# Will this change to a Trainium2 kernel pass its check?

The kernel runs 3 model parts in a row (vith, stable3, phimoe) on the 8 cores of one Trainium2 chip. It is written with Tile and Bass and kept as a source tree under src/, which a build step joins into one file. The check builds it, runs it in the instruction-level simulator with the race detector on, and compares the outputs with a reference. The source before the change passes.

## The change

~~~diff
--- a/src/common/norm.py
+++ b/src/common/norm.py
@@ -1,4 +1,4 @@
-from src.common.types import FN, OP
+from src.common.types import EPS, OP
 def part(k, n, x, rows, width, quarters):
     w = width // 4
     for i in quarters:
@@ -23,14 +23,4 @@
     mv = k.t.mv[rows, n % 3]
     k.dve.wait_ge(k.s.n_rs, n + 1)
     k.dve.tensor_scalar(out, x, mv[:, 0:1], mv[:, 2:3], OP.subtract, OP.mult).then_inc(k.s.n_xn, 1)
-def shift(k, n):
-    s, mv = k.s, k.t.mv[:, n % 3]
-    k.pool.tensor_scalar(mv[:, 5:6], mv[:, 0:1], -1.0, None, OP.mult).then_inc(s.n_sh, 1)
-    k.pool.wait_ge(s.n_rs, n + 1)
-    k.pool.wait_ge(s.n_sh, 1)
-    k.pool.tensor_tensor(mv[:, 4:5], mv[:, 5:6], mv[:, 2:3], OP.mult).then_inc(s.n_sh, 1)
-def center_act(k, n, x, rows, out):
-    mv = k.t.mv[rows, n % 3]
-    k.act.wait_ge(k.s.n_sh, 2)
-    k.act.activation(out, x, FN.Identity, scale=mv[:, 2:3], bias=mv[:, 4:5]).then_inc(k.s.n_xn, 1)
 
--- a/src/common/sems.py
+++ b/src/common/sems.py
@@ -4,7 +4,7 @@
     "mark_v", "mark_f", "mark_s",
     "cst", "cst_d",
     "colf", "wsc", "wsv", "wup",
-    "n_st", "n_ag", "n_sd", "n_rs", "n_sh", "n_xn",
+    "n_st", "n_ag", "n_sd", "n_rs", "n_xn",
     "rv",
     "cb_a", "cb_d",
     "rp",
--- a/src/phimoe/experts.py
+++ b/src/phimoe/experts.py
@@ -55,7 +55,7 @@
         lo = c * 1024 + u * 512
         yield slot[:, u, :], T.back2[:, i * 128 : i * 128 + 128], T.yx2[:, lo : lo + 512], True, True
 def landed(k, eng, last):
-    for n in range(N[last] - 11, N[last] + 1):
+    for n in range(N[last] - 7, N[last] + 1):
         eng.wait_ge(k.s.ld[n % 16], 16 * (n // 16 + 1))
 def ring(k, q, a, d):
     s = k.s
--- a/src/phimoe/finish.py
+++ b/src/phimoe/finish.py
@@ -1,7 +1,8 @@
 from src.common.exchange import GAIN, push, to_first
 from src.common.types import OP
 from src.phimoe.config import ROWS
-def send_input(k):
+def send_input(k, after_a):
+    k.pool.wait_ge(k.s.a_free, after_a)
     for h in range(2):
         dst, src = k.t.res[:, :, h * 128 : h * 128 + 128], k.t.y1[ROWS, h * 1024 : h * 1024 + 1024]
         push(k, dst, src, k.s.r_res, k.s.t_y, rearrange="R (i p) (S n) -> S (R p) i n", sizes={"i": 2, "S": 8})
--- a/src/phimoe/norm.py
+++ b/src/phimoe/norm.py
@@ -4,16 +4,15 @@
 def give_credit(k, after_a):
     k.pool.wait_ge(k.s.a_full, after_a)
     credit(k, k.s.cr3)
-def part(k, n, quarters):
-    return norm.part(k, n, k.t.y1[ROWS, :2048], ROWS, 2048, quarters)
 def root(k, n, after_a):
-    k.dve.wait_ge(k.s.a_free, after_a)
-    norm.root(k, n, ROWS, part(k, n, range(2, 4)))
-    norm.shift(k, n)
+    for c in range(4):
+        k.dve.wait_ge(k.s.a_free, after_a[c // 2])
+        last = norm.part(k, n, k.t.y1[ROWS, :2048], ROWS, 2048, [c])
+    norm.root(k, n, ROWS, last)
 def send(k, n):
     for sem in (k.s.t_p1, k.s.t_p2):
-        k.act.wait_ge(sem, 2 * SENT)
-    norm.center_act(k, n, k.t.y1[ROWS, :2048], ROWS, k.t.h[ROWS, :])
+        k.dve.wait_ge(sem, 2 * SENT)
+    norm.center(k, n, k.t.y1[ROWS, :2048], ROWS, k.t.h[ROWS, :])
     k.pool.wait_ge(k.s.n_xn, n + 1)
     k.pool.wait_ge(k.s.cr3, GAIN)
     push(k, k.t.hall[:], k.t.h[ROWS, :], k.s.r_h, k.s.t_h, repeat="R (i p) n -> S (R p) i n", sizes={"i": 2})
--- a/src/stable3/finish.py
+++ b/src/stable3/finish.py
@@ -1,23 +1,21 @@
 from src.common.exchange import GAIN, credit, to_first
 from src.common.fold import chunk, sums
 from src.stable3.out_proj import arrived
-def fold_rows(k, h, n):
-    s, T, pe, rows = k.s, k.t, k.pe, slice(32, 64)
-    eng, copy, free, full, ring = ((k.dve, k.dve.tensor_copy, s.d_free, s.d_full, k.pd), (k.act, k.act.copy, s.a_free, s.a_full, k.pa))[h]
-    slot = ring[n % 2]
+def fold_rows(k, h, a):
+    s, T, pe, act, rows, slot = k.s, k.t, k.pe, k.act, slice(32, 64), k.pa[a % 2]
     for i in range(2):
         pe.wait_ge(arrived(k, i)[h], GAIN)
-    pe.wait_ge(free, max(n - 1, 0))
+    pe.wait_ge(s.a_free, max(a - 1, 0))
     sums(k, slot, T.inbox3, 1280 * h, 320, last=False)
     for c in range(4):
         op = pe.matmul(slot[chunk(c), 0, :320], T.eye[:96, rows], T.y0[:, 320 * c : 320 * c + 320], start=False, stop=True)
-    op.then_inc(full, 1)
-    eng.wait_ge(full, n + 1)
+    op.then_inc(s.a_full, 1)
+    act.wait_ge(s.a_full, a + 1)
     for c in range(4):
         lo = 1280 * h + 320 * c
-        op = copy(T.y1[rows, lo : lo + 320], slot[chunk(c), 0, :320])
-    op.then_inc(free, 1)
-    return n + 1
+        op = act.copy(T.y1[rows, lo : lo + 320], slot[chunk(c), 0, :320])
+    op.then_inc(s.a_free, 1)
+    return a + 1
 def fold_tile(k, i, a):
     s, T, pe, act, slot = k.s, k.t, k.pe, k.act, k.pa[a % 2]
     pe.wait_ge(s.a_free, max(a - 1, 0))
@@ -31,11 +29,11 @@
     act.wait_ge(s.a_full, a + 1)
     act.copy(T.y1b[:, i], slot[:, :, :320]).then_inc(s.a_free, 1)
     return a + 1
-def give_credit(k, after_a, after_d):
+def give_credit(k, after_a):
     k.pool.wait_ge(k.s.a_free, after_a)
-    k.pool.wait_ge(k.s.d_free, after_d)
     credit(k, k.s.cr2)
-def send_rows(k, y1):
+def send_rows(k, y1, after_a):
+    k.pool.wait_ge(k.s.a_free, after_a)
     dst = y1[:, :].rearrange("(i r p) n -> r i p n", i=2, r=8)
     for rank, send in to_first(k):
         send(dst[rank], k.t.y1[32:64, :], k.s.r_y10, k.s.t_y)
--- a/src/stable3/order.py
+++ b/src/stable3/order.py
@@ -8,11 +8,11 @@
 from src.stable3 import attend, finish, out_proj, qkv
 from src.vith import finish as vith_finish
 from src.vith import order as vith_order
-def chunk(k, i, c, a, d, held, ring):
-    n = out_proj.project(k, i, c, (a, d)[ring], held, ring)
-    a, d = (a, n) if ring else (n, d)
-    if c % 2:
-        out_proj.send(k, i, c // 2, a, d)
+def chunk(k, i, c, a, d, held):
+    if c % 2 == 0:
+        return out_proj.project(k, i, c, a, held), d
+    d = out_proj.project(k, i, c, d, held)
+    out_proj.send(k, i, c // 2, a, d)
     return a, d
 def scores(k, i, a, d, cols):
     for b in range(2):
@@ -26,47 +26,50 @@
     u = t + 1
     def also(place, a, d):
         return extra[place](a, d) if place in extra else (a, d)
-    a = rows = qkv.project(k, "qk", t, a)
+    a = qkv.project(k, "qk", t, a)
+    rows = a
+    a = qkv.project(k, "v", t, a)
     qkv.rotate(k, t, rows)
-    d = qkv.project(k, "v", t, d, by=k.dve)
-    a, d = also("v", a, d)
+    d = also("v", a, d)[1]
     qkv.project(k, "qk", u, a + 1, range(5))
     cols = qkv.columns(k, t, a)
     if t == 0:
         warm.table(k, FN.Exp)
     a = rows = qkv.project(k, "qk", u, a + 1, range(5, 10))
     a, d = also("qk", a, d)
-    qkv.rotate(k, u, rows)
     d = scored = scores(k, t, a, d, cols)
     a, d = also("scores", a, d)
-    qkv.project(k, "v", u, a + 1, range(7))
-    cols = qkv.columns(k, u, a)
+    qkv.project(k, "v", u, a, range(6))
+    qkv.rotate(k, u, rows)
     d = lifted = attend.lift_tile(k, t, d, scored)
-    a = qkv.project(k, "v", u, a + 1, range(7, 10))
+    a = qkv.project(k, "v", u, a, range(6, 10))
     if t == 2:
         phimoe_norm.give_credit(k, a)
         k.w3_read = a
     a, d = also("v_u", a, d)
     a = weighed = weights(k, t, a, lifted)
+    a = cols = qkv.columns(k, u, a)
     a, d = also("weights", a, d)
+    d = mixed = attend.values(k, t, d, weighed)
+    a, d = also("values", a, d)
     d = attend.row_max(k, u, 0, d, cols)
-    a, d = also("maxima", a, d)
+    a = flipped = out_proj.flip_mix(k, t, a, mixed)
     d = scored = attend.row_max(k, u, 1, d, cols)
-    d = mixed = attend.values(k, t, d, weighed)
+    a, d = also("mix", a, d)
+    a, d = chunk(k, t, 0, a, d, flipped)
     d = lifted = attend.lift_tile(k, u, d, scored)
-    a = flipped = out_proj.flip_mix(k, t, a, mixed)
     if t == 0:
         k.act.wait_ge(k.s.t_p0, 2 * SENT)
+    a, d = chunk(k, t, 1, a, d, flipped)
     a = weighed = weights(k, u, a, lifted)
-    for c, ring in enumerate((1, 1, 0)):
-        a, d = chunk(k, t, c, a, d, flipped, ring)
+    a, d = chunk(k, t, 2, a, d, flipped)
     d = mixed = attend.values(k, u, d, weighed)
-    a, d = chunk(k, t, 3, a, d, flipped, 0)
+    a, d = chunk(k, t, 3, a, d, flipped)
     a = flipped = out_proj.flip_mix(k, u, a, mixed)
     a, d = also("last", a, d)
     for c in range(4):
-        a, d = chunk(k, u, c, a, d, flipped, c % 2)
-        if t == 0 and c == 1:
+        a, d = chunk(k, u, c, a, d, flipped)
+        if t == 0 and c == 0:
             qkv.order_tokens(k, 1)
     return a, d
 def first(k, a, d, y0):
@@ -79,34 +82,30 @@
     def third_rows(a, d):
         return a, vith_order.fold(k, 2, d)
     phimoe_load.middle_b(k)
-    a, d = pair(k, 0, a, d, v=second_rows, weights=second_columns, last=third_rows)
+    a, d = pair(k, 0, a, d, v=second_rows, values=second_columns, last=third_rows)
     phimoe_load.late_b(k, d)
     phimoe_load.late_a0(k)
     vith_finish.send_rows(k, y0, (2, 0), d)
     return a, d
 def second(k, a, d, y1):
     rows = []
-    def fold_low(a, d):
-        d = finish.fold_rows(k, 0, d)
-        k.dve.wait_ge(k.s.d_free, d)
-        phimoe_norm.part(k, 9, range(2))
-        return a, d
-    def fold_high(a, d):
-        a = finish.fold_rows(k, 1, a)
+    def fold(a, d):
+        a = finish.fold_rows(k, len(rows), a)
         rows.append(a)
-        finish.give_credit(k, a, d)
-        phimoe_finish.send_input(k)
+        if len(rows) == 2:
+            finish.give_credit(k, a)
+            phimoe_finish.send_input(k, a)
         return a, d
     def rows_out(a, d):
-        finish.send_rows(k, y1)
+        finish.send_rows(k, y1, rows[1])
         return a, d
+    def backs(a, d):
+        return a, route.backs(k, d)
     def norm(a, d):
-        phimoe_norm.root(k, 9, rows[0])
+        phimoe_norm.root(k, 9, rows)
         return a, d
     def send(a, d):
         phimoe_norm.send(k, 9)
         return a, d
-    def backs(a, d):
-        return a, route.backs(k, d)
-    return pair(k, 2, a, d, v=fold_low, qk=fold_high, v_u=rows_out, weights=norm, maxima=send, last=backs)
+    return pair(k, 2, a, d, qk=fold, scores=fold, v_u=rows_out, weights=norm, values=send, last=backs)
 
--- a/src/stable3/out_proj.py
+++ b/src/stable3/out_proj.py
@@ -12,9 +12,9 @@
     k.act.wait_ge(s.a_full, a + 1)
     k.act.copy(T.mT3[:, i % 2], out).then_inc(s.a_free, 1)
     return a + 1
-def project(k, i, c, n, after_a, ring):
+def project(k, i, c, n, after_a):
     s, T, pe = k.s, k.t, k.pe
-    eng, free, full, ps = ((k.act, s.a_free, s.a_full, k.pa), (k.dve, s.d_free, s.d_full, k.pd))[ring]
+    eng, free, full, ps = ((k.act, s.a_free, s.a_full, k.pa), (k.dve, s.d_free, s.d_full, k.pd))[c % 2]
     ps, sent = ps[n % 2], (s.t_q0, s.t_q1)[i % 2]
     if c == 0:
         pe.wait_ge(s.a_free, after_a)
--- a/src/stable3/qkv.py
+++ b/src/stable3/qkv.py
@@ -23,14 +23,13 @@
     pool.memset(T.qk3[:, :, :HEADS, 80:82].bitcast(I32), 0)
     pool.memset(T.qk3[:, :, HEADS:, 80:82].bitcast(I32), ONE)
     pool.memset(T.qk3[:, :, :, 82:].bitcast(I32), 0).then_inc(k.s.cst_d, 1)
-def project(k, part, t, n, js=range(KT), by=None):
-    s, T, pe, act = k.s, k.t, k.pe, by or k.act
-    free, full, ring = (s.d_free, s.d_full, k.pd) if by else (s.a_free, s.a_full, k.pa)
-    slot, parts = ring[n % 2], {"qk": (0, 1), "v": (2,)}[part]
+def project(k, part, t, n, js=range(KT)):
+    s, T, pe, act = k.s, k.t, k.pe, k.act
+    slot, parts = k.pa[n % 2], {"qk": (0, 1), "v": (2,)}[part]
     if js[0] == 0:
         pe.wait_ge(s.hn, t + 1)
         pe.wait_ge(s.cb_d, 10)
-        pe.wait_ge(free, max(n - 1, 0))
+        pe.wait_ge(s.a_free, max(n - 1, 0))
     for j in js:
         tokens = T.hn[:, j, t * 128 : t * 128 + 128]
         for u, x in enumerate(parts):
@@ -39,12 +38,12 @@
         return n
     for u, x in enumerate(parts):
         op = pe.matmul(slot[:, u, :320], T.rows4[:], T.row3[:, :, x * 160 : x * 160 + 160], start=False, stop=True)
-    op.then_inc(full, 1)
+    op.then_inc(s.a_full, 1)
     act.wait_ge(s.cst_d, 3)
-    act.wait_ge(full, n + 1)
+    act.wait_ge(s.a_full, n + 1)
     heads = slot[:, : len(parts), :320].rearrange("p s (h e) -> p s h e", e=80)
     if part == "v":
-        (act.tensor_copy if by else act.copy)(T.v3[:, t, :, :80], heads[:, 0]).then_inc(free, 1)
+        act.copy(T.v3[:, t, :, :80], heads[:, 0]).then_inc(s.a_free, 1)
     else:
         act.wait_ge(s.rp, 2 * max(t - 1, 0))
         rot, rest = (x.rearrange("p (s h) e -> p s h e", s=2) for x in (T.rot[:, t % 2], T.qk3[:, t]))
~~~

## Review

The diff reorders the calls of pair in src/stable3/order.py, moves the hooks of second, and shortens the range in landed of src/phimoe/experts.py from twelve entries to eight. This look asks in what order the unchanged parts of pair and first put work on the a and d rings, and where w3_read is set.

~~~text
$ cat -n src/stable3/order.py | sed -n '1,80p'
1	from src.common import warm
2	from src.common.exchange import SENT
3	from src.common.types import FN
4	from src.phimoe import finish as phimoe_finish
5	from src.phimoe import load as phimoe_load
6	from src.phimoe import norm as phimoe_norm
7	from src.phimoe import route
8	from src.stable3 import attend, finish, out_proj, qkv
9	from src.vith import finish as vith_finish
10	from src.vith import order as vith_order
11	def chunk(k, i, c, a, d, held, ring):
12	    n = out_proj.project(k, i, c, (a, d)[ring], held, ring)
13	    a, d = (a, n) if ring else (n, d)
14	    if c % 2:
15	        out_proj.send(k, i, c // 2, a, d)
16	    return a, d
17	def scores(k, i, a, d, cols):
18	    for b in range(2):
19	        d = attend.row_max(k, i, b, d, cols)
20	    return d
21	def weights(k, i, a, lifted):
22	    for b in range(2):
23	        a = attend.weights(k, i, b, a, lifted)
24	    return a
25	def pair(k, t, a, d, **extra):
26	    u = t + 1
27	    def also(place, a, d):
28	        return extra[place](a, d) if place in extra else (a, d)
29	    a = rows = qkv.project(k, "qk", t, a)
30	    qkv.rotate(k, t, rows)
31	    d = qkv.project(k, "v", t, d, by=k.dve)
32	    a, d = also("v", a, d)
33	    qkv.project(k, "qk", u, a + 1, range(5))
34	    cols = qkv.columns(k, t, a)
35	    if t == 0:
36	        warm.table(k, FN.Exp)
37	    a = rows = qkv.project(k, "qk", u, a + 1, range(5, 10))
38	    a, d = also("qk", a, d)
39	    qkv.rotate(k, u, rows)
40	    d = scored = scores(k, t, a, d, cols)
41	    a, d = also("scores", a, d)
42	    qkv.project(k, "v", u, a + 1, range(7))
43	    cols = qkv.columns(k, u, a)
44	    d = lifted = attend.lift_tile(k, t, d, scored)
45	    a = qkv.project(k, "v", u, a + 1, range(7, 10))
46	    if t == 2:
47	        phimoe_norm.give_credit(k, a)
48	        k.w3_read = a
49	    a, d = also("v_u", a, d)
50	    a = weighed = weights(k, t, a, lifted)
51	    a, d = also("weights", a, d)
52	    d = attend.row_max(k, u, 0, d, cols)
53	    a, d = also("maxima", a, d)
54	    d = scored = attend.row_max(k, u, 1, d, cols)
55	    d = mixed = attend.values(k, t, d, weighed)
56	    d = lifted = attend.lift_tile(k, u, d, scored)
57	    a = flipped = out_proj.flip_mix(k, t, a, mixed)
58	    if t == 0:
59	        k.act.wait_ge(k.s.t_p0, 2 * SENT)
60	    a = weighed = weights(k, u, a, lifted)
61	    for c, ring in enumerate((1, 1, 0)):
62	        a, d = chunk(k, t, c, a, d, flipped, ring)
63	    d = mixed = attend.values(k, u, d, weighed)
64	    a, d = chunk(k, t, 3, a, d, flipped, 0)
65	    a = flipped = out_proj.flip_mix(k, u, a, mixed)
66	    a, d = also("last", a, d)
67	    for c in range(4):
68	        a, d = chunk(k, u, c, a, d, flipped, c % 2)
69	        if t == 0 and c == 1:
70	            qkv.order_tokens(k, 1)
71	    return a, d
72	def first(k, a, d, y0):
73	    def second_rows(a, d):
74	        d = vith_order.fold(k, 1, d)
75	        vith_finish.norm_group(k, 8, 1, d)
76	        return a, d
77	    def second_columns(a, d):
78	        return a, vith_finish.flip_group(k, 8, 1, d)
79	    def third_rows(a, d):
80	        return a, vith_order.fold(k, 2, d)
~~~

The printed order shows that w3_read is set to the ring count a after the v product of tile u when t is 2, in both versions; lines 81 on were not shown. From landed and w3_read in the diff, this look asks where landed is called, and where N, ld and w3_read are set and read.

~~~text
$ grep -rnE 'landed\(|\bN\[|N = |s\.ld\b|w3_read|late_b|late_a0|middle_b|a_read|def (late|middle|early)' src
src/stable3/order.py:48:        k.w3_read = a
src/stable3/order.py:81:    phimoe_load.middle_b(k)
src/stable3/order.py:83:    phimoe_load.late_b(k, d)
src/stable3/order.py:84:    phimoe_load.late_a0(k)
src/stable3/weights.py:9:            act.wait_ge(s.ld[N[n] % 16], 16 * (N[n] // 16 + 1))
src/stable3/weights.py:11:            dve.wait_ge(s.ld[N[n] % 16], 16 * (N[n] // 16 + 1))
src/stable3/weights.py:18:    n = N["b_s"]
src/stable3/weights.py:19:    k.dve.wait_ge(k.s.ld[n % 16], 16 * (n // 16 + 1))
src/stable3/weights.py:26:        pe.wait_ge(s.ld[N[n] % 16], 16 * (N[n] // 16 + 1))
src/stable3/out_proj.py:23:            pe.wait_ge(s.ld[N[w] % 16], 16 * (N[w] // 16 + 1))
src/stable3/load.py:10:def early(k):
src/stable3/load.py:15:def late(k, after_a):
src/stable3/qkv.py:16:        pool.wait_ge(k.s.ld[N[n] % 16], 16 * (N[n] // 16 + 1))
src/common/stream.py:6:N = {name: n for n, name in enumerate(ORDER)}
src/common/stream.py:8:    n, eng = N[name], eng or k.sp
src/common/stream.py:10:        eng.wait_ge(k.s.ld[(n - window) % 16], 16 * ((n - window) // 16 + 1))
src/common/stream.py:11:    eng.dma_start(out=dst, in_=src, **how).then_inc(k.s.ld[n % 16], 16)
src/common/exchange.py:3:GAIN = 16
src/common/kernel.py:10:    k.s.ld = [tc.alloc_semaphore(f"ld{i}") for i in range(16)]
src/vith/norm2.py:17:    pool.wait_ge(s.ld[N["b_down"] % 16], 16 * (N["b_down"] // 16 + 1))
src/vith/mlp.py:33:    pe.wait_ge(s.ld[N["w_down"] % 16], 16 * (N["w_down"] // 16 + 1))
src/vith/order.py:30:    prep.to_float(k, 0, 20, N["b_a"], 1)
src/vith/order.py:70:    prep.to_float(k, 20, 45, N["b_down"], 2)
src/vith/order.py:72:    prep.to_float(k, 45, 117, N["b_p"], 3)
src/vith/out_proj.py:9:        pool.wait_ge(s.ld[N[n] % 16], 16 * (N[n] // 16 + 1))
src/vith/out_proj.py:37:        pe.wait_ge(s.ld[N[w] % 16], 16 * (N[w] // 16 + 1))
src/vith/embed.py:8:        n = N[name]
src/vith/embed.py:9:        k.dve.wait_ge(k.s.ld[n % 16], 16 * (n // 16 + 1))
src/vith/prep.py:8:    for i in range(max(last - 15, 0), last + 1) if count > 1 else (N["g_a"], N["b_a"]):
src/vith/prep.py:9:        k.dve.wait_ge(k.s.ld[i % 16], 16 * (i // 16 + 1))
src/vith/prep.py:13:        eng.wait_ge(k.s.ld[N[f"w_{n}"] % 16], 16 * (N[f"w_{n}"] // 16 + 1))
src/vith/prep.py:23:    lo, n = COLS["b_a"][0], N["b_a"]
src/vith/prep.py:24:    k.dve.wait_ge(k.s.ld[n % 16], 16 * (n // 16 + 1))
src/vith/prep.py:31:        pe.wait_ge(s.ld[N[x] % 16], 16 * (N[x] // 16 + 1))
src/vith/prep.py:45:    pe.wait_ge(s.ld[N["w_up"] % 16], 16 * (N["w_up"] // 16 + 1))
src/phimoe/experts.py:57:def landed(k, eng, last):
src/phimoe/experts.py:58:    for n in range(N[last] - 11, N[last] + 1):
src/phimoe/experts.py:59:        eng.wait_ge(k.s.ld[n % 16], 16 * (n // 16 + 1))
src/phimoe/experts.py:79:    landed(k, pe, "up17")
src/phimoe/experts.py:103:    landed(k, k.pe, "dn13")
(49 lines in all)
~~~

Callers of landed are experts.py 79 for up17 and 103 for dn13, N is set in src/common/stream.py and ld is allocated in src/common/kernel.py; the 40 printed of 49 lines show the set of w3_read only. Following landed and N, this look asks where the order of loads in ORDER comes from.

~~~text
$ cat -n src/common/stream.py | sed -n '1,20p'
1	from src.phimoe import plan as phimoe
2	from src.stable3 import plan as stable3
3	from src.vith import plan as vith
4	ORDER = vith.FIRST + vith.SECOND + stable3.SMALL + phimoe.EARLY + vith.W_O + stable3.EARLY + vith.THIRD
5	ORDER += phimoe.FIRST + phimoe.MIDDLE + stable3.LATE + phimoe.MIDDLE_B + phimoe.LATE_B + phimoe.LATE_A0 + phimoe.LATE_A1
6	N = {name: n for n, name in enumerate(ORDER)}
7	def load(k, name, dst, src, window=16, eng=None, **how):
8	    n, eng = N[name], eng or k.sp
9	    if n >= window:
10	        eng.wait_ge(k.s.ld[(n - window) % 16], 16 * ((n - window) // 16 + 1))
11	    eng.dma_start(out=dst, in_=src, **how).then_inc(k.s.ld[n % 16], 16)
~~~

The order of loads comes from ORDER in src/common/stream.py, whose printed lines 6 to 11 number the names, wait a window back and count on ld. From the calls of landed at experts.py 79 and 103, this look asks which tiles the down pieces read behind that wait.

~~~text
$ cat -n src/phimoe/experts.py | sed -n '50,110p'
50	            w = T.w_dn_b[:, j, cols] if x and j < 3 else (T.w_dn_a0, T.w_dn_a1)[j // 2][:, j % 2, cols]
51	            yield slot[64 * x : 64 * x + 64, 0, :], T.hid4[:, j, 64 * x : 64 * x + 64], w, j == 0, j == 3
52	def back_pieces(k, slot, i, c):
53	    T = k.t
54	    for u in range(2):
55	        lo = c * 1024 + u * 512
56	        yield slot[:, u, :], T.back2[:, i * 128 : i * 128 + 128], T.yx2[:, lo : lo + 512], True, True
57	def landed(k, eng, last):
58	    for n in range(N[last] - 11, N[last] + 1):
59	        eng.wait_ge(k.s.ld[n % 16], 16 * (n // 16 + 1))
60	def ring(k, q, a, d):
61	    s = k.s
62	    return ((k.act, s.a_free, s.a_full, a, k.pa[a % 2]), (k.dve, s.d_free, s.d_full, d, k.pd[d % 2]))[q % 2]
63	def gather(k, a, d):
64	    s = k.s
65	    k.pe.wait_ge(s.r_h, GAIN)
66	    for q in range(4):
67	        eng, free, full, n, slot = ring(k, q, a, d)
68	        k.pe.wait_ge(free, max(n - 1, 0))
69	        multiply(k, gather_pieces(k, slot, q)).then_inc(full, 1)
70	        eng.wait_ge(full, n + 1)
71	        gathered(k, eng, slot, q).then_inc(free, 1)
72	        a, d = a + (q % 2 == 0), d + q % 2
73	    return a, d
74	def clear(k):
75	    k.dve.memset(k.t.hid_rows[:, UNITS:], 0.0)
76	    k.dve.memset(k.t.hid4[:64, 3, 64:], 0.0)
77	def gates(k, a, d):
78	    s, T, pe, act, slot = k.s, k.t, k.pe, k.act, k.pa[a % 2]
79	    landed(k, pe, "up17")
80	    for q, (free, n) in enumerate(((s.a_free, a - 1), (s.d_free, d - 1), (s.a_free, a), (s.d_free, d))):
81	        pe.wait_ge(free, n)
82	        op = multiply(k, unit_pieces(k, slot, "gate", range(4 * q, 4 * q + 4)))
83	    op.then_inc(s.a_full, 1)
84	    act.wait_ge(s.a_full, a + 1)
85	    act.activation(T.sg[:], slot[:, 0, :UNITS], FN.Silu).then_inc(s.a_free, 1)
86	    return a + 1
87	def hidden(k, d, after_a):
88	    s, T, pe, dve = k.s, k.t, k.pe, k.dve
89	    pe.wait_ge(s.d_free, max(d - 1, 0))
90	    multiply(k, unit_pieces(k, k.pd[d % 2], "up")).then_inc(s.d_full, 1)
91	    dve.wait_ge(s.a_free, after_a)
92	    dve.wait_ge(s.d_full, d + 1)
93	    dve.tensor_tensor(T.hid_rows[:, :UNITS], T.sg[:], k.pd[d % 2][:, 0, :UNITS], OP.mult).then_inc(s.d_free, 1)
94	    return d + 1
95	def units(k, d):
96	    s = k.s
97	    k.pe.wait_ge(s.d_free, d)
98	    flip_units(k, k.pd[d % 2]).then_inc(s.d_full, 1)
99	    k.dve.wait_ge(s.d_full, d + 1)
100	    flipped_units(k, k.dve.tensor_copy, k.pd[d % 2]).then_inc(s.d_free, 1)
101	    return d + 1
102	def down(k, a, d, send):
103	    landed(k, k.pe, "dn13")
104	    k.pe.wait_ge(k.s.d_free, d)
105	    for c in range(4):
106	        eng, free, full, n, slot = ring(k, c + 1, a, d)
107	        k.pe.wait_ge(free, max(n - 1, 0))
108	        multiply(k, down_pieces(k, slot, c)).then_inc(full, 1)
109	        eng.wait_ge(full, n + 1)
110	        out, gate = k.t.yx[:, c * 512 : c * 512 + 512], k.t.slot[:, 1:]
~~~

Down pieces read w_dn_b, w_dn_a0 and w_dn_a1, and gates and down wait for the last entries up to up17 and dn13 in ORDER, a concatenation of plan lists. From phimoe in stream.py line 1, this look asks which names stand in those lists, and whether src/phimoe/plan.py shows the memory of these tiles.

~~~text
$ cat -n src/phimoe/plan.py | sed -n '1,60p'
1	from concourse import mybir
2	from src.common.types import BF, F32
3	from src.phimoe.config import PIECES
4	TENSORS = {
5	    "gates": (8352, (128, 2, 2), BF, 0, 8),
6	    "gates_all": (8896, (128, 2, 16), BF, 0, 8),
7	    "chosen_all": (8960, (128, 2, 16), BF, 4, 8),
8	    "gates_f": (11808, (128, 4), F32, 4, 8),
9	    "chosen": (11840, (128, 4), F32, 4, 8),
10	    "chosen_b": (11872, (128, 4), BF, 4, 8),
11	    "count": (11904, (128, 1), mybir.dt.int32, 4, 8),
12	    "route": (11936, (128, 72), F32, 4, 8),
13	    "pick": (12224, (128, 2, 128), BF, 4, 8),
14	    "pick_g": (12736, (128, 2, 128), BF, 4, 8),
15	    "place_b": (13248, (128, 2, 16), BF, 4, 8),
16	    "slot": (13312, (128, 2), F32, 4, 9),
17	    "places": (14144, (16, 2, 128), BF, 4, 9),
18	    "w_gate0": (75776, (128, 16, 448), BF, 3, 8),
19	    "w_gate1": (90112, (128, 12, 448), BF, 3, 8),
20	    "w_gate1b": (100864, (128, 4, 448), BF, 4, 8),
21	    "w_upm": (104448, (128, 2, 16, 448), BF, 4, 8),
22	    "w_dn_b": (62720, (128, 3, 2048), BF, 7, 8),
23	    "w_dn_a0": (190336, (128, 2, 2048), BF, 7, 8),
24	    "w_dn_a1": (39936, (128, 2, 2048), BF, 8, 8),
25	    "h": (58624, (64, 2048), BF, 7, 7),
26	    "hall": (31744, (128, 2, 2048), BF, 8, 8),
27	    "hid_rows": (4768, (128, 512), BF, 8, 8),
28	    "sg": (48128, (128, 448), F32, 8, 8),
29	    "hid4": (29696, (128, 4, 128), BF, 8, 8),
30	    "hxT": (25600, (128, 16, 128), BF, 8, 8),
31	    "yx": (16384, (128, 2048), BF, 8, 9),
32	    "backs": (50944, (128, 8, 256), BF, 7, 9),
33	    "inbox4": (200576, (128, 2, 8, 128), BF, 8, 9),
34	    "res": (177152, (128, 2, 256), BF, 7, 9),
35	    "y2": (199552, (128, 2, 2, 128), BF, 8, 9),
36	    "part4": (133120, (128, 2, 2048), BF, 8, 9),
37	    "yx2": (141312, (128, 2048), BF, 8, 9),
38	    "extra": (145408, (128, 2048), BF, 8, 9),
39	    "back2": (149504, (128, 256), BF, 8, 9),
40	}
41	EARLY = ["g_p", "b_p", "gates", "gates_all"]
42	FIRST = [f"gate0{i}" for i in range(PIECES)] + [f"gate1{i}" for i in range(PIECES - 2)]
43	MIDDLE = [f"gate1{i}" for i in range(PIECES - 2, PIECES)] + [f"up{x}{i}" for i in range(PIECES // 2 - 1) for x in range(2)]
44	MIDDLE_B = [f"up{x}{i}" for i in range(PIECES // 2 - 1, PIECES) for x in range(2)]
45	LATE_A0 = ["dn00", "dn01"]
46	LATE_B = [f"dn1{j}" for j in range(3)]
47	LATE_A1 = ["dn020", "dn021", "dn03", "dn13"]
~~~

The plan lines give the places of w_dn_b, w_dn_a0 and w_dn_a1 and the names of the loads, and not the engines that load them. From phimoe_load in src/stable3/order.py lines 81 to 84, this look asks which engine, which window and which prior waits each load of src/phimoe/load.py has.

~~~text
$ cat -n src/phimoe/load.py | sed -n '1,60p'
1	import concourse.bass as bass
2	from src.common.exchange import GAIN, SENT
3	from src.common.stream import load
4	from src.phimoe import experts
5	from src.phimoe.config import PIECES
6	from src.phimoe.plan import FIRST, MIDDLE, MIDDLE_B
7	from src.vith.load import column
8	def early(k):
9	    column(k, "g_p", k.ins["phimoe_g_m"])
10	    column(k, "b_p", k.ins["phimoe_b_m"])
11	    gates = k.ins["phimoe_gates"].rearrange("(i p) x -> p i x", p=128)
12	    load(k, "gates", k.t.gates[:], gates[:, :, bass.ds(k.pid * 2, 2)])
13	    load(k, "gates_all", k.t.gates_all[:], gates)
14	def piece(k, n, x, i, window):
15	    T, m = k.t, 16 // PIECES
16	    w = k.ins[f"phimoe_w_{n}"][x].rearrange("(p j) n -> p j n", p=128)[:, m * i : m * i + m]
17	    load(k, f"{n}{x}{i}", experts.block(k, n, x, slice(m * i, m * i + m)), w, window=window)
18	def first(k, after_d):
19	    k.sp.wait_ge(k.s.d_full, after_d)
20	    k.sp.wait_ge(k.s.r_h22, GAIN)
21	    for name in FIRST:
22	        piece(k, "gate", int(name[4]), int(name[5]), 4)
23	def middle(k, after_a):
24	    k.sp.wait_ge(k.s.a_free, after_a)
25	    k.sp.wait_ge(k.s.cb_d, 10)
26	    k.sp.wait_ge(k.s.r_in0, 2 * GAIN)
27	    for name in MIDDLE:
28	        piece(k, name[:-2], int(name[-2]), int(name[-1]), 5)
29	def middle_b(k):
30	    k.sp.wait_ge(k.s.r_n1, GAIN)
31	    for name in MIDDLE_B:
32	        piece(k, "up", int(name[2]), int(name[3]), 5)
33	def late_a0(k):
34	    k.sp.wait_ge(k.s.hn, 4)
35	    for j in range(2):
36	        load(k, f"dn0{j}", k.t.w_dn_a0[:, j], k.ins["phimoe_w_down"][0, j * 128 : j * 128 + 128, :], window=4)
37	def late_b(k, after_d):
38	    t, w = k.t, k.ins["phimoe_w_down"]
39	    for sem in (k.s.t_p1, k.s.t_p2, k.s.t_q1):
40	        k.sp.wait_ge(sem, 2 * SENT)
41	    k.sp.wait_ge(k.s.d_full, after_d)
42	    for j in range(3):
43	        load(k, f"dn1{j}", t.w_dn_b[:, j], w[1, j * 128 : j * 128 + 128, :], window=4)
44	def late(k):
45	    t, w = k.t, k.ins["phimoe_w_down"]
46	    k.sp.wait_ge(k.s.a_full, k.w3_read)
47	    k.sp.wait_ge(k.s.r_h, GAIN)
48	    for h in range(2):
49	        cols = slice(h * 1024, h * 1024 + 1024)
50	        load(k, f"dn02{h}", t.w_dn_a1[:, 0, cols], w[0, 256:384, cols], window=8)
51	    for x in range(2):
52	        load(k, f"dn{x}3", t.w_dn_a1[64 * x : 64 * x + 64, 1], w[x, 384:, :], window=8)
~~~

For dn13 the list order puts dn10 eight places back, outside the new range, but load.py 52 issues dn13 with window 8; for up17 the names ahead of MIDDLE_B still matter. Open also: buffers shared in attention, part called four times, h now written by DVE, hall and credits. From attend in pair, this look asks which buffers and waits src/stable3/attend.py uses.

~~~text
$ cat -n src/stable3/attend.py | sed -n '1,80p'
1	from src.common.flip import blocks
2	from src.common.softmax import exp_scores, lift, multiply, neg_max, weigh
3	from src.common.types import AX
4	from src.stable3.config import HEADS
5	def tile(x, h, i):
6	    return x[:, h, i * 128 : i * 128 + 128]
7	def weights_of(k, i, b):
8	    T = k.t
9	    return ((T.P3a0, T.P3a1), (T.P3b0, T.P3b1))[i % 2][b]
10	def row_max(k, i, b, d, after_a):
11	    T, ps, n = k.t, k.pd[d % 2], (i + 1) * 128
12	    k.pe.wait_ge(k.s.a_free, after_a)
13	    pieces = []
14	    for x in range(2):
15	        h = 2 * b + x
16	        pieces.append((ps[:, x, :n], tile(T.qkT3, h, i), T.qkT3[:, HEADS + h, :n], True, False))
17	        pieces.append((ps[:, x, n - 128 : n], T.eye[:], T.low[:], False, True))
18	    return neg_max(k, d, pieces, ps[:, :, :n], T.qk3[:, i, 2 * b : 2 * b + 2, 80], AX.X)
19	def lift_tile(k, i, d, scored):
20	    T, flat = k.t, blocks(k.pd[d % 2], 4, 128)
21	    return lift(k, d, max(scored, d - 1), flat, [T.qk3[:, i, h, :] for h in range(HEADS)], flat, T.qkT3[:, :HEADS, i * 128 : i * 128 + 128])
22	def weights(k, i, b, a, after_d):
23	    T, ps, n = k.t, k.pa[a % 2], (i + 1) * 128
24	    k.pe.wait_ge(k.s.d_free, after_d)
25	    pieces = []
26	    for x in range(2):
27	        h = 2 * b + x
28	        for j in range(i + 1):
29	            pieces.append((ps[:, x, j * 128 : j * 128 + 128], tile(T.qkT3, HEADS + h, j), tile(T.qkT3, h, i), True, j < i))
30	        pieces.append((ps[:, x, n - 128 : n], T.eye[:], T.lowT[:], False, True))
31	    return exp_scores(k, a, pieces, [(weights_of(k, i, b)[:, :, :n], ps[:, :, :n])])
32	def values(k, i, d, after_a):
33	    s, T, pe = k.s, k.t, k.pe
34	    sums = k.pd[d % 2][:, 0, :324].rearrange("p (h e) -> p h e", e=81)
35	    pe.wait_ge(s.a_free, after_a)
36	    pe.wait_ge(s.d_free, max(d - 1, 0))
37	    pieces = [(sums[:, h, :], tile(weights_of(k, i, h // 2), h % 2, j), T.v3[:, j, h, :], j == 0, j == i) for h in range(HEADS) for j in range(i + 1)]
38	    multiply(k, pieces).then_inc(s.d_full, 1)
39	    return weigh(k, d, 4 + i, sums, 4, T.mix3[:, i, :320].rearrange("p (h e) -> p h e", e=80))
~~~

The load lines show windows 4, 5 and 8 and one engine, sp; the memory of stable3 tiles is not shown there. From the stable3 plan named in stream.py lines 2 and 5, this look asks which loads stand in stable3.LATE between MIDDLE and MIDDLE_B, and which tiles lie at the offsets of h, hall and w_dn_a1.

~~~text
$ cat -n src/stable3/plan.py | sed -n '1,60p'
1	from src.common.types import BF, F32
2	TENSORS = {
3	    "row3": (9856, (128, 2, 480), BF, 2, 7),
4	    "bcol": (11776, (128, 20, 32), BF, 0, 2),
5	    "cs": (15616, (128, 4, 20), BF, 0, 7),
6	    "sn": (15776, (128, 4, 20), BF, 0, 7),
7	    "angles": (15936, (128, 2, 4, 10), BF, 0, 7),
8	    "raw3": (101376, (128, 3, 2, 10, 320), BF, 0, 3),
9	    "w3": (31744, (128, 10, 3, 320), BF, 2, 7),
10	    "tmp3": (195456, (128, 2, 960), F32, 2, 3),
11	    "alln": (190336, (128, 2, 8, 10, 32), BF, 4, 6),
12	    "hn": (200576, (128, 10, 512), BF, 4, 7),
13	    "w_o3": (16384, (128, 3, 2560), BF, 5, 7),
14	    "P3a0": (162816, (128, 2, 384), BF, 5, 7),
15	    "P3a1": (55040, (128, 2, 384), BF, 5, 7),
16	    "P3b0": (56576, (128, 2, 512), BF, 5, 7),
17	    "P3b1": (186496, (128, 2, 512), BF, 6, 7),
18	    "qkT3": (133120, (128, 8, 512), BF, 5, 7),
19	    "qk3": (141312, (128, 4, 8, 128), BF, 5, 7),
20	    "v3": (149504, (128, 4, 4, 81), BF, 5, 7),
21	    "part3": (152576, (128, 2, 2560), BF, 6, 7),
22	    "y1": (178816, (64, 2560), BF, 7, 9),
23	    "y1b": (20480, (128, 2, 2, 320), BF, 8, 9),
24	    "mix3": (4768, (128, 4, 384), BF, 4, 7),
25	    "inbox3": (165376, (128, 2, 2560), BF, 5, 9),
26	    "mT3": (175616, (128, 2, 3, 128), BF, 5, 7),
27	    "rot": (210816, (128, 2, 8, 20), F32, 5, 7),
28	    "turn": (2848, (128, 2, 8, 20), F32, 5, 7),
29	}
30	SMALL = ["g_s", "b_s", "cos", "sin"]
31	EARLY = ["q0", "q1", "k0", "k1", "v0", "v1"]
32	LATE = ["w_o30", "w_o31", "w_o32"]
~~~

stable3.LATE is w_o30 to w_o32; w3 at 31744 holds 128 rows of 10*3*320 BF, so hall and w_dn_a1 lie in it, and P3b0 at 56576 ends where h begins. From norm.part, now called once per quarter, and norm.center, this look asks which counts and slots each call uses in src/common/norm.py.

~~~text
$ cat -n src/common/norm.py | sed -n '1,40p'
1	from src.common.types import FN, OP
2	def part(k, n, x, rows, width, quarters):
3	    w = width // 4
4	    for i in quarters:
5	        op = k.dve.bn_stats(k.t.st[rows, n % 3, i, :], x[:, i * w : (i + 1) * w])
6	    return op
7	def whole(k, n, x, rows):
8	    for i, cols in enumerate((slice(0, 512), slice(512, 1024), slice(1024, 1280))):
9	        op = k.dve.bn_stats(k.t.st[rows, n % 3, i, :], x[:, cols])
10	    return op
11	def root(k, n, rows, last, pieces=4):
12	    s, dve = k.s, k.dve
13	    st, mv = k.t.st[rows, n % 3, :pieces], k.t.mv[rows, n % 3]
14	    last.then_inc(s.n_st, 1)
15	    dve.wait_ge(s.n_st, n + 1)
16	    dve.bn_aggr(mv[:, 0:2], st[:]).then_inc(s.n_ag, 1)
17	    k.pool.wait_ge(s.n_ag, n + 1)
18	    mv = k.t.mv[:, n % 3]
19	    k.pool.tensor_tensor(mv[:, 3:4], mv[:, 1:2], k.t.eps[:, 0:1], OP.add).then_inc(s.n_sd, 1)
20	    k.pool.wait_ge(s.n_sd, n + 1)
21	    k.pool.tensor_tensor(mv[:, 2:3], mv[:, 3:4], k.t.eps[:, 1:2], OP.pow).then_inc(s.n_rs, 1)
22	def center(k, n, x, rows, out):
23	    mv = k.t.mv[rows, n % 3]
24	    k.dve.wait_ge(k.s.n_rs, n + 1)
25	    k.dve.tensor_scalar(out, x, mv[:, 0:1], mv[:, 2:3], OP.subtract, OP.mult).then_inc(k.s.n_xn, 1)
26	def shift(k, n):
27	    s, mv = k.s, k.t.mv[:, n % 3]
28	    k.pool.tensor_scalar(mv[:, 5:6], mv[:, 0:1], -1.0, None, OP.mult).then_inc(s.n_sh, 1)
29	    k.pool.wait_ge(s.n_rs, n + 1)
30	    k.pool.wait_ge(s.n_sh, 1)
31	    k.pool.tensor_tensor(mv[:, 4:5], mv[:, 5:6], mv[:, 2:3], OP.mult).then_inc(s.n_sh, 1)
32	def center_act(k, n, x, rows, out):
33	    mv = k.t.mv[rows, n % 3]
34	    k.act.wait_ge(k.s.n_sh, 2)
35	    k.act.activation(out, x, FN.Identity, scale=mv[:, 2:3], bias=mv[:, 4:5]).then_inc(k.s.n_xn, 1)
~~~

The attention code shows P3a and P3b by i % 2 and waits on a_free and d_free through the counts handed in; in pair, cols is the count that columns returns. From qkv.project, rotate and columns in the diff, this look asks which engine rotates, what columns waits for, and which counts they return in src/stable3/qkv.py.

~~~text
$ cat -n src/stable3/qkv.py | sed -n '24,95p'
24	    pool.memset(T.qk3[:, :, HEADS:, 80:82].bitcast(I32), ONE)
25	    pool.memset(T.qk3[:, :, :, 82:].bitcast(I32), 0).then_inc(k.s.cst_d, 1)
26	def project(k, part, t, n, js=range(KT), by=None):
27	    s, T, pe, act = k.s, k.t, k.pe, by or k.act
28	    free, full, ring = (s.d_free, s.d_full, k.pd) if by else (s.a_free, s.a_full, k.pa)
29	    slot, parts = ring[n % 2], {"qk": (0, 1), "v": (2,)}[part]
30	    if js[0] == 0:
31	        pe.wait_ge(s.hn, t + 1)
32	        pe.wait_ge(s.cb_d, 10)
33	        pe.wait_ge(free, max(n - 1, 0))
34	    for j in js:
35	        tokens = T.hn[:, j, t * 128 : t * 128 + 128]
36	        for u, x in enumerate(parts):
37	            pe.matmul(slot[:, u, :320], tokens, T.w3[:, j, x], start=j == 0, stop=False)
38	    if js[-1] < KT - 1:
39	        return n
40	    for u, x in enumerate(parts):
41	        op = pe.matmul(slot[:, u, :320], T.rows4[:], T.row3[:, :, x * 160 : x * 160 + 160], start=False, stop=True)
42	    op.then_inc(full, 1)
43	    act.wait_ge(s.cst_d, 3)
44	    act.wait_ge(full, n + 1)
45	    heads = slot[:, : len(parts), :320].rearrange("p s (h e) -> p s h e", e=80)
46	    if part == "v":
47	        (act.tensor_copy if by else act.copy)(T.v3[:, t, :, :80], heads[:, 0]).then_inc(free, 1)
48	    else:
49	        act.wait_ge(s.rp, 2 * max(t - 1, 0))
50	        rot, rest = (x.rearrange("p (s h) e -> p s h e", s=2) for x in (T.rot[:, t % 2], T.qk3[:, t]))
51	        act.copy(rot, heads[:, :, :, :20])
52	        act.copy(rest[:, :, :, 20:80], heads[:, :, :, 20:]).then_inc(s.a_free, 1)
53	    return n + 1
54	def rotate(k, t, after_a):
55	    s, T, dve = k.s, k.t, k.dve
56	    cs, sn = (x[:, t, :].unsqueeze(1).to_broadcast([128, 8, 20]) for x in (T.cs, T.sn))
57	    rot, turn = T.rot[:, t % 2], T.turn
58	    dve.wait_ge(s.cst_d, 3)
59	    dve.wait_ge(s.a_free, after_a)
60	    dve.wait_ge(s.rp, 2 * t)
61	    dve.tensor_tensor(turn[:, 0], rot, cs, OP.mult)
62	    dve.tensor_tensor(turn[:, 1, :, :10], rot[:, :, 10:], sn[:, :, :10], OP.mult)
63	    dve.tensor_tensor(turn[:, 1, :, 10:], rot[:, :, :10], sn[:, :, 10:], OP.mult).then_inc(s.rp, 1)
64	    dve.wait_ge(s.rp, 2 * t + 1)
65	    dve.tensor_tensor(T.qk3[:, t, :, :20], turn[:, 0], turn[:, 1], OP.add).then_inc(s.rp, 1)
66	def columns(k, t, a):
67	    s, T = k.s, k.t
68	    out = blocks(k.pa[a % 2], 8, 128)
69	    k.pe.wait_ge(s.rp, 2 * t + 2)
70	    k.pe.wait_ge(s.a_free, max(a - 1, 0))
71	    for i in range(8):
72	        op = k.pe.transpose(out[:, i, :], T.qk3[:, t, i, :], T.eye[:])
73	    op.then_inc(s.a_full, 1)
74	    k.act.wait_ge(s.a_full, a + 1)
75	    k.act.copy(T.qkT3[:, :, t * 128 : t * 128 + 128], out).then_inc(s.a_free, 1)
76	    return a + 1
~~~

norm.part adds no count, so one call per quarter keeps n_st; DVE rotates and columns waits on rp. Still open: chunk 0 of pair 0 now lets ACT write part3 ahead of its t_p0 wait, w_o3 windows, EPS, and leftovers of n_sh. From those names, this look asks who waits on t_p0, and where w_o3 loads and EPS stand.

~~~text
$ grep -rnE 't_p[012]|t_q[01]|\bsent\b|EPS\b|n_sh|center_act|norm\.shift|w_o3|part3|window=' src
src/stable3/order.py:59:        k.act.wait_ge(k.s.t_p0, 2 * SENT)
src/stable3/plan.py:13:    "w_o3": (16384, (128, 3, 2560), BF, 5, 7),
src/stable3/plan.py:21:    "part3": (152576, (128, 2, 2560), BF, 6, 7),
src/stable3/plan.py:32:LATE = ["w_o30", "w_o31", "w_o32"]
src/stable3/out_proj.py:18:    ps, sent = ps[n % 2], (s.t_q0, s.t_q1)[i % 2]
src/stable3/out_proj.py:22:        for w in ("w_o30", "w_o31", "w_o32"):
src/stable3/out_proj.py:28:            op = pe.matmul(ps[:, u, :320], T.mT3[:, i % 2, j, :], T.w_o3[:, j, lo : lo + 320], start=j == 0, stop=j == 2)
src/stable3/out_proj.py:32:        eng.wait_ge(sent, 2 * SENT)
src/stable3/out_proj.py:33:    out = T.part3[:, i % 2, c * 640 : c * 640 + 640].rearrange("p (u n) -> p u n", u=2)
src/stable3/out_proj.py:46:    scatter_tile(k, T.inbox3[:, i % 2, cols], T.part3[:, i % 2, cols], arrived(k, i)[h], (s.t_q0, s.t_q1)[i % 2])
src/stable3/load.py:18:    k.dve.memset(k.t.w_o3[64:, 2], 0.0).then_inc(k.s.cst, 1)
src/stable3/load.py:21:        load(k, f"w_o3{j}", k.t.w_o3[:n, j], w[j * 128 : j * 128 + n, :], window=4)
src/schedule.py:10:    vith_sends = (s.t_mix, 2), (s.t_h20, 1), (s.t_h2, 3), (s.t_n, 2), (s.t_p0, 2), (s.t_p1, 2), (s.t_p2, 2)
src/schedule.py:11:    other_sends = (s.t_q0, 4), (s.t_q1, 4), (s.t_h, 1), (s.t_m, 2), (s.t_y, 10), (s.t_cr, 4), (s.hello, 1)
src/common/norm.py:28:    k.pool.tensor_scalar(mv[:, 5:6], mv[:, 0:1], -1.0, None, OP.mult).then_inc(s.n_sh, 1)
src/common/norm.py:30:    k.pool.wait_ge(s.n_sh, 1)
src/common/norm.py:31:    k.pool.tensor_tensor(mv[:, 4:5], mv[:, 5:6], mv[:, 2:3], OP.mult).then_inc(s.n_sh, 1)
src/common/norm.py:32:def center_act(k, n, x, rows, out):
src/common/norm.py:34:    k.act.wait_ge(k.s.n_sh, 2)
src/common/sections.py:5:        "bcol rows4 angles raw3 w3 tmp3 alln hn w_o3 gates gates_f chosen chosen_b count route pick pick_g place_b slot places gates_all "
src/common/sections.py:9:        "eye low lowT sel eps st mv rcp x1 inbox y0 n1 nT row3 rows4 w3 alln hn w_o3 w_upm cs sn P3a0 P3a1 P3b0 P3b1 part3 "
src/common/sections.py:13:        "eye low lowT sel eps st mv rcp y0 row3 rows4 w3 hn w_o3 cs sn P3a0 P3a1 P3b0 P3b1 part3 y1 qkT3 qk3 v3 mix3 inbox3 "
src/common/stream.py:7:def load(k, name, dst, src, window=16, eng=None, **how):
src/common/consts.py:1:from src.common.types import AX, BF, EPS, F32, I32, NEG, ONE, OP
src/common/consts.py:33:    dve.memset(t.eps[:, 0:1], EPS)
src/common/exchange.py:8:def push(k, dst, src, recv, sent, **pattern):
src/common/exchange.py:9:    k.pool.remote_dma_broadcast_einops(dst, src, recv, sent, **pattern)
src/common/exchange.py:10:def scatter_tile(k, inbox, part, recv, sent):
src/common/exchange.py:11:    push(k, inbox, part, recv, sent, rearrange="R (S p) n -> S (R p) n")
src/common/exchange.py:18:        def send(dst, src, recv, sent, own=True, quarter=None):
src/common/exchange.py:25:                k.pool.remote_dma(dst, src, recv, sent, peer.peer_pid, peer.peer_routing_id, mask)
src/common/exchange.py:28:                    k.pool.sem_inc(sent, SENT - engines)
src/common/sems.py:7:    "n_st", "n_ag", "n_sd", "n_rs", "n_sh", "n_xn",
src/common/sems.py:19:    "t_p0", "t_p1", "t_p2", "t_q0", "t_q1", "t_m",
src/common/types.py:5:EPS, SCALE, NEG = 1e-6, 0.111803399, -(2.0**100)
src/vith/norm2.py:37:    for i, (recv, sent) in enumerate(((s.r_h20, s.t_h20), (s.r_h20b, s.t_h2))):
src/vith/norm2.py:38:        push(k, k.t.h2r[:, i], k.t.h2[lo + i : lo + 32 : 2, :], recv, sent, repeat="R p n -> S (R p) n")
src/vith/mlp.py:10:    return ((k.t.part0[:], k.s.t_p0), (k.t.part1[:], k.s.t_p1), (k.t.part2[:], k.s.t_p2))[m % 3]
src/vith/mlp.py:32:    room, sent = part(k, m)
src/vith/mlp.py:49:            eng.wait_ge(sent, SENT * (m // 3))
(51 lines in all)
~~~

w_o3 loads have window 4 and consts.py imports EPS from types.py; the 40 printed of 51 lines show a t_p0 wait on ACT at order.py 59. The rings of project now follow c % 2, so this look asks when the wait on t_q at out_proj.py 32 applies, and what send and flip_mix wait for.

~~~text
$ cat -n src/stable3/out_proj.py | sed -n '1,50p'
1	from src.common.exchange import GAIN, SENT, scatter_tile
2	from src.common.flip import blocks
3	from src.common.stream import N
4	def flip_mix(k, i, a, after_d):
5	    s, T, pe = k.s, k.t, k.pe
6	    out = blocks(k.pa[a % 2], 3, 128)
7	    pe.wait_ge(s.d_free, after_d)
8	    pe.wait_ge(s.a_free, max(a - 1, 0))
9	    for j in range(3):
10	        op = pe.transpose(out[:, j, :], T.mix3[:, i, j * 128 : j * 128 + 128], T.eye[:])
11	    op.then_inc(s.a_full, 1)
12	    k.act.wait_ge(s.a_full, a + 1)
13	    k.act.copy(T.mT3[:, i % 2], out).then_inc(s.a_free, 1)
14	    return a + 1
15	def project(k, i, c, n, after_a, ring):
16	    s, T, pe = k.s, k.t, k.pe
17	    eng, free, full, ps = ((k.act, s.a_free, s.a_full, k.pa), (k.dve, s.d_free, s.d_full, k.pd))[ring]
18	    ps, sent = ps[n % 2], (s.t_q0, s.t_q1)[i % 2]
19	    if c == 0:
20	        pe.wait_ge(s.a_free, after_a)
21	        pe.wait_ge(s.cst, 5)
22	        for w in ("w_o30", "w_o31", "w_o32"):
23	            pe.wait_ge(s.ld[N[w] % 16], 16 * (N[w] // 16 + 1))
24	    pe.wait_ge(free, max(n - 1, 0))
25	    for u in range(2):
26	        lo = c * 640 + u * 320
27	        for j in range(3):
28	            op = pe.matmul(ps[:, u, :320], T.mT3[:, i % 2, j, :], T.w_o3[:, j, lo : lo + 320], start=j == 0, stop=j == 2)
29	    op.then_inc(full, 1)
30	    eng.wait_ge(full, n + 1)
31	    if i >= 2:
32	        eng.wait_ge(sent, 2 * SENT)
33	    out = T.part3[:, i % 2, c * 640 : c * 640 + 640].rearrange("p (u n) -> p u n", u=2)
34	    (eng.copy if eng is k.act else eng.tensor_copy)(out, ps[:, :, :320]).then_inc(free, 1)
35	    return n + 1
36	def arrived(k, i):
37	    s = k.s
38	    return ((s.r_in2, s.r_in3), (s.r_in2b, s.r_in3b))[i % 2]
39	def send(k, i, h, after_a, after_d):
40	    s, T = k.s, k.t
41	    cols = slice(h * 1280, h * 1280 + 1280)
42	    if i == 2 and h == 0:
43	        k.pool.wait_ge(s.cr2, GAIN)
44	    k.pool.wait_ge(s.a_free, after_a)
45	    k.pool.wait_ge(s.d_free, after_d)
46	    scatter_tile(k, T.inbox3[:, i % 2, cols], T.part3[:, i % 2, cols], arrived(k, i)[h], (s.t_q0, s.t_q1)[i % 2])
~~~

The t_q wait at out_proj.py 31-32 applies to each chunk of tiles 2 and 3, whatever its ring, and send waits on both rings, so the new c % 2 rings keep part3 guarded. Unread and open: the vith placement under h and part3, and the engine of order_tokens.

## Verdict

1. The change moves the v copy of tile t and fold 0 from DVE to ACT, center to DVE, alternates projection rings, moves hooks and narrows landed to eight loads.
2. Loads weigh most. For dn13 the list puts dn10 eight places back; dn13 is issued with window 8 (load.py 52), so sp waits for dn10 first (stream.py 10). For up17, w_o31, w_o32, up03 and up13 drop out; the window of 5 (load.py 32) makes sp wait for these four before issuing later MIDDLE_B loads that landed still awaits.
3. norm.part adds no count (norm.py 2-6). Quarters 0-1 end at column 1024, inside fold 0 (1280); quarters 2-3 wait for rows[1].
4. hall and w_dn_a1 lie in w3; credit and late still wait on a_full after the last w3 product. columns reads qk3.
5. h begins at 58624, where P3b0 ends; the t_p1 and t_p2 waits move to DVE with the write.
6. part3: out_proj.py 31-32 waits on every chunk of tiles 2-3; send waits on both rings. Before the change, chunk 0 stood after ACT's t_p0 wait (order.py 59-62), but on the DVE ring.
7. rp order (qkv.py 60, 69) and ring counts stay consistent; the pool has issued root before it waits for n_xn, so no cycle shows.
8. Open: vith placement and order_tokens were not read; likely harmless. Outcome: passes.

Forecast: passes.

## The check

~~~text
tile_stack_vith_stable3_phimoe.py: 45 modules, 1926 lines
Relative error of output 0 in the simulator: 3.502e-03
Relative error of output 1 in the simulator: 5.018e-03
Relative error of output 2 in the simulator: 6.048e-03
1 passed
~~~

## What the pass rests on

The run passed with three relative errors near 5e-03, so part3, h and the loads held. Behind the wait in gates, up03 and up13, which hidden reads, now rest on the MIDDLE_B window of 5 alone among the lines read. From load and its dma_start in stream.py 11, this look asks whether the docs give DMAs of one queue an order among themselves.

~~~text
$ grep -rnE '(FIFO|in order|out of order|race detector|RaceCondition|unordered|happens.before).*' docs
(library or docs, not printed)
~~~

From then_inc on dma_start in stream.py 11, this look asks whether the library text says how the race detector orders two DMAs that one engine has issued, and which file holds that.

~~~text
$ grep -rnE '(RaceCondition|race.detect|vector.clock|happens.before|DMA.*(FIFO|in order|out of order|unordered|complet))' lib/concourse
(library or docs, not printed)
~~~

From landed at experts.py 79 and block in load.py 17, this look asks which tile and rows the up pieces fill, and in what order unit_pieces reads them on PE after the wait.

~~~text
$ cat -n src/phimoe/experts.py | sed -n '1,52p'
1	from src.common.consts import col
2	from src.common.exchange import GAIN
3	from src.common.flip import blocks
4	from src.common.softmax import multiply
5	from src.common.stream import N
6	from src.common.types import FN, OP
7	from src.phimoe.config import UNITS
8	def gather_pieces(k, slot, q):
9	    T = k.t
10	    for j in range(4):
11	        for i in range(2):
12	            yield slot[:, 0, j * 128 : j * 128 + 128], T.hall[:, i, 4 * q + j :: 16], T.pick[:, i, :], i == 0, i == 1
13	def gathered(k, eng, slot, q):
14	    for j in range(4):
15	        b, ps = 4 * q + j, slot[:, 0, j * 128 : j * 128 + 128]
16	        if eng is k.act:
17	            op = eng.activation(k.t.hxT[:, b, :], ps, FN.Identity, scale=col(k, "g_p", b), bias=col(k, "b_p", b))
18	        else:
19	            op = eng.tensor_scalar(k.t.hxT[:, b, :], ps, col(k, "g_p", b), col(k, "b_p", b), OP.mult, OP.add)
20	    return op
21	def block(k, n, x, b):
22	    T = k.t
23	    if n == "up":
24	        return T.w_upm[:, x, b]
25	    if x == 0:
26	        return T.w_gate0[:, b]
27	    if isinstance(b, slice):
28	        return T.w_gate1[:, b] if b.start < 12 else T.w_gate1b[:, b.start - 12 : b.stop - 12]
29	    return T.w_gate1[:, b] if b < 12 else T.w_gate1b[:, b - 12]
30	def unit_pieces(k, slot, n, blocks=range(16)):
31	    for b in blocks:
32	        for x in range(2):
33	            rows = slice(64 * x, 64 * x + 64)
34	            yield slot[rows, 0, :UNITS], k.t.hxT[:, b, rows], block(k, n, x, b), b == 0, b == 15
35	def flip_units(k, slot):
36	    out = blocks(slot, 5, 128)
37	    for j, lo in enumerate((0, 128, 256, 384, 320)):
38	        op = k.pe.transpose(out[:, j, :], k.t.hid_rows[:, lo : lo + 128], k.t.eye[:])
39	    return op
40	def flipped_units(k, copy, slot):
41	    out = blocks(slot, 5, 128)
42	    copy(k.t.hid4[:, :3], out[:, :3])
43	    copy(k.t.hid4[:, 3, :64], out[:, 3, :64])
44	    return copy(k.t.hid4[64:, 3, 64:], out[64:, 4, 64:])
45	def down_pieces(k, slot, c):
46	    T = k.t
47	    cols = slice(c * 512, c * 512 + 512)
48	    for j in range(4):
49	        for x in range(2):
50	            w = T.w_dn_b[:, j, cols] if x and j < 3 else (T.w_dn_a0, T.w_dn_a1)[j // 2][:, j % 2, cols]
51	            yield slot[64 * x : 64 * x + 64, 0, :], T.hid4[:, j, 64 * x : 64 * x + 64], w, j == 0, j == 3
52	def back_pieces(k, slot, i, c):
~~~

In docs, 05-dma-engines.md line 425 treats two descriptors that share both the SDMA engine and the queue: once the later is complete, the earlier has surely finished its reads, but not surely its writes. unit_pieces reads both experts' up pieces. The grep in lib pointed to race_detector.pyi lines 133 and 141, on completions that descriptors prove. This look asks whether a later up piece could prove up03 and up13 complete there.

~~~text
$ cat -n lib/concourse/race_detector.pyi | sed -n '120,175p'
(library or docs, not printed)
~~~

race_detector.pyi 125-143 describes the call prove_dma_ring_prefix and its flag proves_earlier_writes. Whether the call is made for a plain dma_start is not stated there. This look asks where in lib/concourse that flag is set and for which DMAs.

~~~text
$ grep -rnE '(SOW\b|proves_earlier_writes|write_order|strong_order|ordered_writes)' lib/concourse
(library or docs, not printed)
~~~

Those lines do not show whether the flag holds for a plain dma_start, and the run does not isolate the window of MIDDLE_B as the order for up03 and up13. The late fold of half 1 gives a clearer guard, the per-quarter wait in root. This patch asks whether DVE has any other order after the ACT copies of fold 1.

In root of src/phimoe/norm.py, quarters 2 and 3 wait for rows[1], the a_free count after ACT has copied fold 1 into columns 1280 to 2559 of y1. Quarters 2 and 3 read columns 1024 to 2047. Waiting for rows[0] leaves DVE with fold 0 alone: on PE, the v product of tile u waits for a_free at rows[1] - 1, and lift_tile adds no later a_free count among the lines read. The bn_stats reads of those columns should then be unordered after the ACT writes, a data race.

~~~diff
--- a/src/phimoe/norm.py
+++ b/src/phimoe/norm.py
@@ -6,7 +6,7 @@
     credit(k, k.s.cr3)
 def root(k, n, after_a):
     for c in range(4):
-        k.dve.wait_ge(k.s.a_free, after_a[c // 2])
+        k.dve.wait_ge(k.s.a_free, after_a[0])
         last = norm.part(k, n, k.t.y1[ROWS, :2048], ROWS, 2048, [c])
     norm.root(k, n, ROWS, last)
 def send(k, n):
~~~

The build should go through and the run should stop with RaceCondition: DVE bn_stats of y1 in quarter 2 against the ACT copy of fold 1. Values are likely right in simulated time, so the detector should be what reports it.

~~~text
tile_stack_vith_stable3_phimoe.py: 45 modules, 1926 lines
E   concourse.bass_interp.WorkerRaceCondition: Worker process crashed during simulation: 1 (exit code 1), 2 (exit code 1), 3 (exit code 1), 4 (exit code 1), 5 (exit code 1), 6 (exit code 1), 7 (exit code 1), 8 (exit code 1)
E   Worker 1 raised bass_rust.RaceCondition: Single-core race (core 0)
E   READ(timed_kernel/y1_165) without proper synchronization with prior op WRITE(timed_kernel/y1_165) which is Activation instruction #121, but this READ is only synchronized with Activation instructions through #120.
E   Prior Instruction I-7498 : ACT TensorCopy wait:S[a_full]>=91 out=[dt.bfloat16@timed_kernel/y1_165_set+83200:[[2560, 32], [1, 320]]] in=[dt.float32@pa0_set:[[1024, 32], [1, 320]]]  layer=timed_kernel
E   Current Instruction I-9313 : DVE BNStats wait:S[a_free]>=90 out=[dt.float32@timed_kernel/st_104_set+2316:[[72, 32], [1, 6]]] in=[dt.bfloat16@timed_kernel/y1_165_set+82944:[[2560, 32], [1, 512]]]  layer=timed_kernel
E   Prior WRITE AP: PhysicalAccessPattern(ap=[[2560, 32], [1, 320]], offset=83200, dtype=dt.bfloat16, dynamic_ap_info=None, memref='timed_kernel/y1_165', memsetref='timed_kernel/y1_165_set', shape_register=None, bass_ap=None)
E   Current READ AP: PhysicalAccessPattern(ap=[[2560, 32], [1, 512]], offset=82944, dtype=dt.bfloat16, dynamic_ap_info=None, memref='timed_kernel/y1_165', memsetref='timed_kernel/y1_165_set', shape_register=None, bass_ap=None)
E   Shadow view of prior WRITE:1715
E   Shadow view of current READ:1762
E   Prior Instruction Traceback:
E     File "test_sim_stack_vith_stable3_phimoe.py", line 1161, in test_tile_stack_vith_stable3_phimoe
E       _rtest()
E     File "test_sim_stack_vith_stable3_phimoe.py", line 867, in test_tile_stack_vith_stable3_phimoe
E       _ret = tile_stack_vith_stable3_phimoe_kernel(tc, ins, outs)
E     File "src/main.py:13, in tile_stack_vith_stable3_phimoe_kernel
E       schedule__run(common_kernel__open_kernel(tc, ins, outs))
E     File "src/schedule.py:42, in schedule__run
E       a, d = stable3_order__second(k, a, d, y1[0])
E     File "src/stable3/order.py:110, in stable3_order__second
E       return stable3_order__pair(k, 2, a, d, qk=fold, scores=fold, v_u=rows_out, weights=norm, values=send, last=backs)
E     File "src/stable3/order.py:41, in stable3_order__pair
E       a, d = also("scores", a, d)
E     File "src/stable3/order.py:28, in also
E       return extra[place](a, d) if place in extra else (a, d)
E     File "src/stable3/order.py:93, in fold
E       a = stable3_finish__fold_rows(k, len(rows), a)
E     File "src/stable3/finish.py:16, in stable3_finish__fold_rows
E       op = act.copy(T.y1[rows, lo : lo + 320], slot[common_fold__chunk(c), 0, :320])
E   Current Instruction Traceback:
E     File "test_sim_stack_vith_stable3_phimoe.py", line 1161, in test_tile_stack_vith_stable3_phimoe
E       _rtest()
E     File "test_sim_stack_vith_stable3_phimoe.py", line 867, in test_tile_stack_vith_stable3_phimoe
E       _ret = tile_stack_vith_stable3_phimoe_kernel(tc, ins, outs)
E     File "src/main.py:13, in tile_stack_vith_stable3_phimoe_kernel
E       schedule__run(common_kernel__open_kernel(tc, ins, outs))
E     File "src/schedule.py:42, in schedule__run
E       a, d = stable3_order__second(k, a, d, y1[0])
E     File "src/stable3/order.py:110, in stable3_order__second
E       return stable3_order__pair(k, 2, a, d, qk=fold, scores=fold, v_u=rows_out, weights=norm, values=send, last=backs)
E     File "src/stable3/order.py:52, in stable3_order__pair
...
E     File "src/common/norm.py:5, in common_norm__part
E       op = k.dve.bn_stats(k.t.st[rows, n % 3, i, :], x[:, i * w : (i + 1) * w])
E   caused by RuntimeError: in instruction I-9313: OpDebugInfo(OpDebugInfoData { op_name: None, tensorizer_id: None, filename: Some("tile_stack_vith_stable3_phimoe.py"), lineno: Some(937), bass_funcname: Some("common_norm__part"), kernel_name: Some("test_tile_stack_vith_stable3_phimoe:timed_kernel"), 
E   (The other workers' errors are in this exception's `raised`, and on stderr.)
1 failed
~~~

## Why

In the changed kernel ACT copies both folds into y1. In root of src/phimoe/norm.py, DVE waits on a_free for rows[0] before bn_stats of quarters 0 and 1, and for rows[1] before quarters 2 and 3. With rows[0] for every quarter the run stopped with RaceCondition: the DVE read of quarter 2, from column 1024, waited for a_free 90, and an ACT copy of fold 1, from column 1280, was not ordered before it. This bears out the rows[1] wait for quarter 2. The runs do not isolate the shorter range in landed, the load windows, the part3 rings or the DVE write of h. In the source before and in the version that passed, each quarter was read behind waits for counts reached after its copies; with quarter 2 one fold short, the detector reported a race.

Read before the verdict: src/stable3/order.py:1-80, src/common/stream.py:1-20, src/phimoe/experts.py:50-110, src/phimoe/plan.py:1-60, src/phimoe/load.py:1-60, src/stable3/attend.py:1-80, src/stable3/plan.py:1-60, src/common/norm.py:1-40, src/stable3/qkv.py:24-95, src/stable3/out_proj.py:1-50.
